# Will this change to a Trainium2 kernel pass its check?

The kernel runs 3 model parts in a row (qwen306, citri, f5) on the 8 cores of one Trainium2 chip. It is written with Tile and Bass and kept as a source tree under src/, which a build step joins into one file. The check builds it, runs it in the instruction-level simulator with the race detector on, and compares the outputs with a reference. The source before the change passes.

## The change

~~~diff
--- a/src/citri/gate.py
+++ b/src/citri/gate.py
@@ -18,8 +18,9 @@
     n = COLS[b]
     with Section(k, f"citri_gate{b}") as s:
         y = [biased(k, s, b, half) for half in range(2)]
-        s.sp.need(y[0])
-        k.stream.pump(s, fill)
+        if fill:
+            s.sp.need(y[0])
+            k.stream.pump(s, fill)
         half = s.dve(nc.vector.tensor_scalar(out=t["lsh"][:, b, :], in0=c.span(f"ls{b}"), scalar1=0.5, scalar2=None, op0=ALU.mult))
         if b == 0:
             y = [blank_outside(k, s, y[i], 3 * i) for i in range(2)]
--- a/src/citri/mix.py
+++ b/src/citri/mix.py
@@ -11,8 +11,7 @@
     for i in range(10 * part, 10 * part + 10):
         m = s.dve(k.nc.vector.tensor_scalar(out=k.t[f"dg{b}"][:, i, :], in0=k.consts.ident[:], scalar1=k.consts.col(f"taps{b}", i), scalar2=None, op0=ALU.mult))
     s.ends_at(m, k.t[f"dg{b}"], k.consts.cols[1], k.consts.ident)
-def mix(k, b, x):
-    block(k, b)
+def sums(k, x):
     x.all_gather((k.t["parts"][:], k.t["part"][:], "R p f -> S p R f"))
 def y_of(k, b, i, n):
     at = (COLS[b] + 1) * (i // 3)
--- a/src/citri/output.py
+++ b/src/citri/output.py
@@ -3,13 +3,16 @@
 from src.citri.config import CT
 from src.common.mm import turn_blocks
 from src.common.order import Section
+from src.qwen306.config import PIECES
 ACT = mybir.ActivationFunctionType
 def own_rows(k):
-    nc, t, c, ar, y0 = k.nc, k.t, k.consts, k.arena, k.q["y0all"]
+    nc, t, c, ar = k.nc, k.t, k.consts, k.arena
     with Section(k, "own_rows") as s:
         turned = s.pe(turn_blocks(s, ar.bank16(6), [t["y1T"][:, i, :] for i in range(CT)]))
-        m = s.act(nc.scalar.copy(y0[:, 0], k.q["y0n"][:]))
-        s.ends_at(m, y0, k.q["y0n"])
+        for i, (c0, c1) in enumerate(PIECES):
+            m = s.act(nc.scalar.copy(k.q[f"y0all{i}"][:, 0], k.q["y0n"][:, c0:c1]))
+            s.ends_at(m, k.q[f"y0all{i}"])
+        s.ends_at(m, k.q["y0n"])
         s.act.need(turned)
         m = s.act(nc.scalar.copy(t["y1all"][0:88, 0], ar.bank16(6)[0:88, 0:768]))
         nc.scalar.preload_act_table(ACT.Exp)
--- a/src/citri/plan.py
+++ b/src/citri/plan.py
@@ -30,7 +30,7 @@
     "diag": (21440, [P, 92], F32),
     "y1T": (21824, [P, 6, 88], BF16),
 }
-IN_RING = {"y1all": (54528, [P, 8, 768], BF16)}
+IN_RING = {"y1all": (33024, [P, 8, 768], BF16)}
 ELSEWHERE = {"cup12": WORK + 36864, "cdown10": WORK + 43008}
 def loads(ins):
     def cut(k):
--- a/src/common/exchange.py
+++ b/src/common/exchange.py
@@ -38,11 +38,13 @@
     def to_zero(self, *moves, sem=0):
         for arm, rank, route in self.arms():
             if not rank:
-                self.cc.wait_entry_barrier(synchronizes=[out[:, 1:] for out, _ in moves])
-            for got, (out, src) in zip(self.cc.sems[sem:], moves):
+                self.cc.wait_entry_barrier(synchronizes=[out[:, 1:] for move in moves for out, _ in move])
+            for got, move in zip(self.cc.sems[sem:], moves):
                 if rank:
-                    self.cc.remote_dma(out[:, rank], src, remote_sem=got, **route(0))
+                    for out, src in move:
+                        self.cc.remote_dma(out[:, rank], src, remote_sem=got, **route(0))
                 else:
                     peers = [logical_to_physical_core_id(arm.logical + r, arm.node_id_4) for r in range(1, 8)]
-                    self.cc.wait_inc(got, sum(route(0, frm=p)["dma_engine_mask"].bit_count() for p in peers), acquire=[out[:, 1:]])
+                    inc = sum(route(0, frm=p)["dma_engine_mask"].bit_count() for p in peers)
+                    self.cc.wait_inc(got, inc * len(move), acquire=[out[:, 1:] for out, _ in move])
 
--- a/src/qwen306/config.py
+++ b/src/qwen306/config.py
@@ -8,4 +8,5 @@
 SCALE = 0.088388348
 A_TILES, B_TILES = (3, 4, 5, 6), (7, 0, 1, 2)
 WARM = 6
+PIECES = (0, 384), (384, 768), (768, 1024)
 
--- a/src/qwen306/output.py
+++ b/src/qwen306/output.py
@@ -1,8 +1,13 @@
 from src.common import kit
+from src.qwen306.config import B_TILES, PIECES
+def rows(k, lo, hi):
+    return [(k.q[f"y0all{i}"][lo:hi], k.q["y0n"][lo:hi, c0:c1]) for i, (c0, c1) in enumerate(PIECES)]
 def store(k):
-    nc, y, out = k.nc, k.q["y0all"], k.outs[0]
+    nc, out = k.nc, k.outs[0]
     with k.tc.If(k.rank(kit.SP) == 0):
-        nc.sync.dma_start(out=out[384:896, :].rearrange("(r t) d -> t r d", t=64), in_=y[0:64])
-        for j, tile in enumerate((7, 0, 1, 2)):
-            nc.sync.dma_start(out=out[128 * tile : 128 * tile + 128, :].rearrange("(r t) d -> t r d", t=16), in_=y[64 + 16 * j : 80 + 16 * j])
+        for i, (c0, c1) in enumerate(PIECES):
+            y = k.q[f"y0all{i}"]
+            nc.sync.dma_start(out=out[384:896, c0:c1].rearrange("(r t) d -> t r d", t=64), in_=y[0:64])
+            for j, tile in enumerate(B_TILES):
+                nc.sync.dma_start(out=out[128 * tile : 128 * tile + 128, c0:c1].rearrange("(r t) d -> t r d", t=16), in_=y[64 + 16 * j : 80 + 16 * j])
 
--- a/src/qwen306/plan.py
+++ b/src/qwen306/plan.py
@@ -1,5 +1,5 @@
 from src.common.arena import BF16, F32, P
-from src.qwen306.config import GROUPS
+from src.qwen306.config import GROUPS, PIECES
 QKV = (("q", 0, 256), ("k", 256, 128), ("v", 384, 128))
 TABLE = {
     **{f"xin{i}": (2048 * i, [P, 1024], BF16) for i in range(8)},
@@ -40,7 +40,7 @@
     "y0T": (31232, [P, 8, 128], BF16),
     "y0n": (33280, [P, 1024], BF16),
 }
-IN_RING = {"y0all": (33024, [P, 8, 1024], BF16)}
+IN_RING = {f"y0all{i}": (at, [P, 8, c1 - c0], BF16) for i, (at, (c0, c1)) in enumerate(zip((54528, 60672, 122112), PIECES))}
 def loads(ins):
     def cut(k):
         return lambda t: t[:].rearrange("p (k n) -> p k n", k=k)
--- a/src/schedule.py
+++ b/src/schedule.py
@@ -2,7 +2,7 @@
 from src.citri import halo
 from src.citri import plan as cplan
 from src.citri.gate import gate
-from src.citri.mix import mix
+from src.citri.mix import block, sums
 from src.common.arena import KEEP
 from src.common.exchange import exchange
 from src.common.kit import ACT, DVE, SP
@@ -53,33 +53,36 @@
 def citri(k):
     t, f = k.t, k.f
     with exchange(k, t["parts"][:]) as x:
-        mix(k, 0, x)
-    gate(k, 0, "fup2", lambda s: setup.condition(k, s))
+        block(k, 0)
+        sums(k, x)
+    gate(k, 0, "fup3", lambda s: setup.condition(k, s))
     mod = (f["mod"][:].rearrange("p (r f) -> p r f", r=8), f["modS"][:], "R p f -> S p R f")
     entry = [(f[f"hA{i}"][:].rearrange("p r k t -> p r (k t)"), f[f"hS{i}"][:].rearrange("p k t -> p (k t)"), "R p f -> S p R f") for i in range(2)]
     entry.append((f["rsA"][:], f["rsS"][:], "R p f -> S p R f"))
-    with exchange(k, t["parts"][:], *(out for out, _, _ in (mod, *entry)), sems=5) as x:
+    y0 = [qwen_output.rows(k, lo, lo + 64) for lo in (0, 64)]
+    with exchange(k, t["parts"][:], *(out for out, _, _ in (mod, *entry)), *(out[:, 1:] for half in y0 for out, _ in half), sems=7) as x:
         x.all_gather(mod, sem=1)
-        mix(k, 1, x)
-        gate(k, 1, "fdown0", lambda s: setup.prepare(k, s), lambda s, i, ready: setup.mean(k, s, i, ready))
+        block(k, 1)
+        x.to_zero(y0[0], sem=5)
+        sums(k, x)
+        x.to_zero(y0[1], sem=6)
+        gate(k, 1, None, lambda s: setup.prepare(k, s), lambda s, i, ready: setup.mean(k, s, i, ready))
         f5_attention.centre(k)
         x.gather_each(*entry[:2], sem=2)
         f5_attention.norm(k)
         x.gather_each(entry[2], sem=4, wait=True)
         citri_output.own_rows(k)
 def f5(k):
-    f = k.f
-    y1, y0a, y0b = ((y, y[:, 0]) for y in (k.t["y1all"][0:88], k.q["y0all"][0:64], k.q["y0all"][64:128]))
-    with exchange(k, f["mA"][:], y1[0][:, 1:], y0a[0][:, 1:], sems=3) as x:
-        x.to_zero(y1, y0a, sem=1)
+    f, y1 = k.f, k.t["y1all"][0:88]
+    with exchange(k, f["mA"][:], y1[:, 1:], sems=2) as x:
+        x.to_zero([(y1, y1[:, 0])], sem=1)
         f5_attention.attention(k)
         x.all_to_all([(f["mA"][:], f["mS"][:])], "R p S t -> S p R t")
     parts = [(f[f"y2all{i}"][:], f[f"y2all{i}"][:, 0]) for i in range(PARTS)]
-    with exchange(k, y0b[0][:, 1:], *(out[:, 1:] for out, _ in parts), stream="out", sems=1 + PARTS) as x:
-        x.to_zero(y0b)
+    with exchange(k, *(out[:, 1:] for out, _ in parts), stream="out", sems=PARTS) as x:
         f5_mlp.mlp(k)
         citri_output.store(k)
         qwen_output.store(k)
-        x.to_zero(*parts, sem=1)
+        x.to_zero(*([part] for part in parts))
     f5_output.store(k)
 
~~~

## Review

The diff moves the y0 gather into the second citri exchange in src/schedule.py, splits y0all into three tiles and moves y1all. What order do the phases run in, and where are the weight chunks pumped and the arena tiles planned in src/schedule.py?

~~~text
$ cat -n src/schedule.py | sed -n '1,80p'
1	from src.citri import output as citri_output
2	from src.citri import halo
3	from src.citri import plan as cplan
4	from src.citri.gate import gate
5	from src.citri.mix import mix
6	from src.common.arena import KEEP
7	from src.common.exchange import exchange
8	from src.common.kit import ACT, DVE, SP
9	from src.f5 import attention as f5_attention
10	from src.f5 import mlp as f5_mlp
11	from src.f5 import output as f5_output
12	from src.f5 import plan as fplan
13	from src.f5 import setup
14	from src.f5.config import PARTS
15	from src.qwen306 import mlp as qmlp
16	from src.qwen306 import output as qwen_output
17	from src.qwen306 import plan as qplan
18	from src.qwen306.attention import Woven
19	from src.qwen306.oproj import own_x
20	from src.qwen306.start import start, vectors
21	def plans(k):
22	    plan = k.arena.plan
23	    k.q = plan(qplan.TABLE, "q") | plan(qplan.IN_RING, "q", 0)
24	    k.t = plan(cplan.TABLE, "c") | plan(cplan.IN_RING, "c", 0)
25	    k.f = plan(fplan.TABLE, "f") | plan(fplan.KEPT, "f", KEEP)
26	    k.stream.plan(qplan.loads(k.ins))
27	    k.stream.plan(cplan.loads(k.ins), cplan.ELSEWHERE)
28	    k.stream.plan(fplan.loads(k.ins))
29	def run(k):
30	    plans(k)
31	    qwen(k)
32	    citri(k)
33	    f5(k)
34	def qwen(k):
35	    q = k.q
36	    start(k)
37	    own_x(k)
38	    k.stream.fill("down2")
39	    vectors(k)
40	    k.stream.fill("cup00")
41	    woven = Woven(k)
42	    for half, stage in (("B", woven.first), ("A", woven.rest)):
43	        with exchange(k, q[f"mixR{half}"][:]) as x:
44	            stage()
45	            x.all_to_all([tuple(q[f"mix{side}{half}"][:].rearrange("p r h t -> p r (h t)") for side in "RS")], "R p S f -> S p R f")
46	    for engines in ((DVE,), (SP, ACT)):
47	        k.rank(*engines)
48	    qmlp.own_pass(k)
49	    with exchange(k, q["partR0"][:], q["partR1"][:], k.t["eA"][:], sems=3) as x:
50	        qmlp.partner_pass(k, x)
51	        qmlp.finish(k, "fwo0")
52	        halo.gather(k, x, 2)
53	def citri(k):
54	    t, f = k.t, k.f
55	    with exchange(k, t["parts"][:]) as x:
56	        mix(k, 0, x)
57	    gate(k, 0, "fup2", lambda s: setup.condition(k, s))
58	    mod = (f["mod"][:].rearrange("p (r f) -> p r f", r=8), f["modS"][:], "R p f -> S p R f")
59	    entry = [(f[f"hA{i}"][:].rearrange("p r k t -> p r (k t)"), f[f"hS{i}"][:].rearrange("p k t -> p (k t)"), "R p f -> S p R f") for i in range(2)]
60	    entry.append((f["rsA"][:], f["rsS"][:], "R p f -> S p R f"))
61	    with exchange(k, t["parts"][:], *(out for out, _, _ in (mod, *entry)), sems=5) as x:
62	        x.all_gather(mod, sem=1)
63	        mix(k, 1, x)
64	        gate(k, 1, "fdown0", lambda s: setup.prepare(k, s), lambda s, i, ready: setup.mean(k, s, i, ready))
65	        f5_attention.centre(k)
66	        x.gather_each(*entry[:2], sem=2)
67	        f5_attention.norm(k)
68	        x.gather_each(entry[2], sem=4, wait=True)
69	        citri_output.own_rows(k)
70	def f5(k):
71	    f = k.f
72	    y1, y0a, y0b = ((y, y[:, 0]) for y in (k.t["y1all"][0:88], k.q["y0all"][0:64], k.q["y0all"][64:128]))
73	    with exchange(k, f["mA"][:], y1[0][:, 1:], y0a[0][:, 1:], sems=3) as x:
74	        x.to_zero(y1, y0a, sem=1)
75	        f5_attention.attention(k)
76	        x.all_to_all([(f["mA"][:], f["mS"][:])], "R p S t -> S p R t")
77	    parts = [(f[f"y2all{i}"][:], f[f"y2all{i}"][:, 0]) for i in range(PARTS)]
78	    with exchange(k, y0b[0][:, 1:], *(out[:, 1:] for out, _ in parts), stream="out", sems=1 + PARTS) as x:
79	        x.to_zero(y0b)
80	        f5_mlp.mlp(k)
~~~

Lines 29 to 33 give the phase order; lines 53 to 80 show that the old y0 transfers began in f5, after own_rows, and the two gate calls there pump up to fup2 and fdown0; the tiles are planned through k.arena.plan and k.stream.plan at lines 21 to 28. How does src/common/exchange.py, which the diff edits, declare semaphores and barriers?

~~~text
$ cat -n src/common/exchange.py | sed -n '1,80p'
1	from contextlib import contextmanager
2	from concourse import mybir
3	from concourse.replica_groups import CoreAddress, get_dma_mask_from_physical, logical_to_physical_core_id
4	ALL = [list(range(8))]
5	@contextmanager
6	def exchange(k, *outs, stream=None, sems=1):
7	    with k.tc.collective(replica_groups=ALL, shared_outs=list(outs), sems=sems, stream=stream, alternate_barrier_sems=True) as cc:
8	        yield Group(k, cc)
9	class Group:
10	    def __init__(self, k, cc):
11	        self.k, self.cc = k, cc
12	    def all_to_all(self, pairs, pattern, sem=0):
13	        inc = sum(self.cc.remote_dma_broadcast_einops(out, src, remote_sem=self.cc.sems[sem], rearrange=pattern) for out, src in pairs)
14	        self.cc.wait_inc(self.cc.sems[sem], inc, acquire=[out for out, _ in pairs])
15	    def all_gather(self, *moves, sem=0):
16	        inc = sum(self.cc.remote_dma_broadcast_einops(out, src, remote_sem=self.cc.sems[sem], repeat=pattern) for out, src, pattern in moves)
17	        self.cc.wait_inc(self.cc.sems[sem], inc, acquire=[out for out, _, _ in moves])
18	    def gather_each(self, *moves, sem=0, wait=False):
19	        for got, (out, src, pattern) in zip(self.cc.sems[sem:], moves):
20	            inc = self.cc.remote_dma_broadcast_einops(out, src, remote_sem=got, repeat=pattern)
21	            self.cc.wait_inc(got, inc, acquire=[out], block_collective=wait and out is moves[-1][0])
22	    def arms(self):
23	        for arm in self.k.tc.SwitchCoreId([mybir.EngineType.Pool]):
24	            rank, me = arm.logical % 8, arm.pa.phys
25	            def route(to, frm=me, arm=arm, rank=rank):
26	                phys = logical_to_physical_core_id(arm.logical - rank + to, arm.node_id_4)
27	                at = CoreAddress.from_physical(phys)
28	                return dict(pid=at.pnc, routing_id=at.rid, dma_engine_mask=get_dma_mask_from_physical(frm, phys))
29	            yield arm, rank, route
30	    def to_partner(self, *moves):
31	        for _, rank, route in self.arms():
32	            way = route(rank ^ 1)
33	            for sem, (out, src) in zip(self.cc.sems, moves):
34	                self.cc.remote_dma(out, src, remote_sem=sem, **way)
35	            got = way["dma_engine_mask"].bit_count()
36	        for sem, (out, _) in zip(self.cc.sems, moves):
37	            self.cc.wait_inc(sem, got, acquire=[out])
38	    def to_zero(self, *moves, sem=0):
39	        for arm, rank, route in self.arms():
40	            if not rank:
41	                self.cc.wait_entry_barrier(synchronizes=[out[:, 1:] for out, _ in moves])
42	            for got, (out, src) in zip(self.cc.sems[sem:], moves):
43	                if rank:
44	                    self.cc.remote_dma(out[:, rank], src, remote_sem=got, **route(0))
45	                else:
46	                    peers = [logical_to_physical_core_id(arm.logical + r, arm.node_id_4) for r in range(1, 8)]
47	                    self.cc.wait_inc(got, sum(route(0, frm=p)["dma_engine_mask"].bit_count() for p in peers), acquire=[out[:, 1:]])
~~~

Lines 38 to 47 show one count per semaphore summed over seven peers, with wait_entry_barrier called on rank 0 alone; the changed code calls to_zero twice in one exchange. How does src/common/stream.py place chunks, and what does pump or fill wait for?

~~~text
$ cat -n src/common/stream.py | sed -n '1,80p'
1	from src.common.arena import BF16, P, RING
2	from src.common.order import Section
3	SEMS = 12
4	class Item:
5	    def __init__(self, name, cols, parts):
6	        self.name, self.cols, self.parts = name, cols, parts
7	        self.at = self.t = self.sem = self.mark = self.section = self.freed = None
8	class Stream:
9	    def __init__(self, kit):
10	        self.kit = kit
11	        self.sems = [kit.tc.alloc_semaphore(f"ring{i}") for i in range(SEMS)]
12	        self.items, self.order, self.issued, self.head = {}, [], 0, 0
13	    def plan(self, loads, elsewhere={}):
14	        for name, cols, parts in loads:
15	            self.items[name] = item = Item(name, cols, parts)
16	            item.at, item.sem = elsewhere.get(name), self.sems[len(self.order) % SEMS]
17	            if item.at is None:
18	                item.at = self.head if self.head + 2 * cols <= RING else 0
19	                self.head = item.at + (2 * cols + 31) // 32 * 32
20	            item.t = self.kit.arena.at(f"w_{name}", [P, cols], BF16, item.at)
21	            self.order.append(item)
22	    def overwritten(self, item):
23	        end = item.at + 2 * item.cols
24	        return [o for o in self.order[: self.order.index(item)] if o.at < end and item.at < o.at + 2 * o.cols]
25	    def fill(self, last):
26	        with Section(self.kit, f"stream_{last}") as s:
27	            self.pump(s, last)
28	    def pump(self, s, last, engine=None):
29	        while self.issued < len(self.order):
30	            item = self.order[self.issued]
31	            self.issued += 1
32	            for before in self.overwritten(item):
33	                assert before.freed, f"{item.name} would overwrite {before.name}, still in use"
34	                if before.freed[0] is s:
35	                    s.sp.need(before.freed[1])
36	            for view, src in item.parts:
37	                item.mark = s.dma(item.sem, view(item.t), src, engine)
38	            item.section = s
39	            s.ends_at(item.mark, item.t)
40	            if item.name == last:
41	                return item
42	    def use(self, s, name):
43	        item = self.items[name]
44	        assert item.section is not None, f"{name} is not loaded yet"
45	        return item, (item.mark if item.section is s else None)
46	    def free(self, s, name, mark):
47	        self.items[name].freed = (s, mark)
48	        s.ends_at(mark, self.items[name].t)
~~~

The diff moves y0all to 54528, 60672 and 122112 and y1all to 33024, and shifts the gate 0 pump to fup3. Which lines of src/ set the plan offsets, the ring base, RING, KEEP, WORK, and name the chunks that pump and fill reach?

~~~text
$ grep -rnE 'RING|KEEP|WORK|KEPT|\.pump\(|\.fill\(|ELSEWHERE|fup|fdown|fwo|y0all|y1all|y2all|y0n' src
src/citri/output.py:8:    nc, t, c, ar, y0 = k.nc, k.t, k.consts, k.arena, k.q["y0all"]
src/citri/output.py:11:        m = s.act(nc.scalar.copy(y0[:, 0], k.q["y0n"][:]))
src/citri/output.py:12:        s.ends_at(m, y0, k.q["y0n"])
src/citri/output.py:14:        m = s.act(nc.scalar.copy(t["y1all"][0:88, 0], ar.bank16(6)[0:88, 0:768]))
src/citri/output.py:16:        s.ends_at(m, t["y1all"], ar.psum[3])
src/citri/output.py:22:            nc.sync.dma_start(out=out[first : first + 8 * n, :].rearrange("(r t) d -> t r d", t=n), in_=t["y1all"][slot : slot + n])
src/citri/gate.py:22:        k.stream.pump(s, fill)
src/citri/plan.py:2:from src.common.arena import BF16, F32, P, WORK
src/citri/plan.py:33:IN_RING = {"y1all": (54528, [P, 8, 768], BF16)}
src/citri/plan.py:34:ELSEWHERE = {"cup12": WORK + 36864, "cdown10": WORK + 43008}
src/schedule.py:6:from src.common.arena import KEEP
src/schedule.py:23:    k.q = plan(qplan.TABLE, "q") | plan(qplan.IN_RING, "q", 0)
src/schedule.py:24:    k.t = plan(cplan.TABLE, "c") | plan(cplan.IN_RING, "c", 0)
src/schedule.py:25:    k.f = plan(fplan.TABLE, "f") | plan(fplan.KEPT, "f", KEEP)
src/schedule.py:27:    k.stream.plan(cplan.loads(k.ins), cplan.ELSEWHERE)
src/schedule.py:38:    k.stream.fill("down2")
src/schedule.py:40:    k.stream.fill("cup00")
src/schedule.py:51:        qmlp.finish(k, "fwo0")
src/schedule.py:57:    gate(k, 0, "fup2", lambda s: setup.condition(k, s))
src/schedule.py:64:        gate(k, 1, "fdown0", lambda s: setup.prepare(k, s), lambda s, i, ready: setup.mean(k, s, i, ready))
src/schedule.py:72:    y1, y0a, y0b = ((y, y[:, 0]) for y in (k.t["y1all"][0:88], k.q["y0all"][0:64], k.q["y0all"][64:128]))
src/schedule.py:77:    parts = [(f[f"y2all{i}"][:], f[f"y2all{i}"][:, 0]) for i in range(PARTS)]
src/qwen306/output.py:3:    nc, y, out = k.nc, k.q["y0all"], k.outs[0]
src/qwen306/start.py:11:        k.stream.pump(s, "wq")
src/qwen306/start.py:12:        k.stream.pump(s, "wv", nc.scalar)
src/qwen306/start.py:26:    k.stream.fill("wo3")
src/qwen306/mlp.py:65:            k.stream.pump(s, "cdown10")
src/qwen306/mlp.py:82:        k.stream.pump(s, "cse1")
src/qwen306/mlp.py:112:        k.stream.pump(s, fill)
src/qwen306/mlp.py:120:        out = s.act(nc.scalar.copy(q["y0n"][:], ar.bank16(0)))
src/qwen306/mlp.py:125:        s.ends_at(out, q["y0n"], ar.psum[0])
src/qwen306/plan.py:41:    "y0n": (33280, [P, 1024], BF16),
src/qwen306/plan.py:43:IN_RING = {"y0all": (33024, [P, 8, 1024], BF16)}
src/common/arena.py:4:RING = 126 * 1024
src/common/arena.py:5:KEEP = RING
src/common/arena.py:6:WORK = KEEP + 8192
src/common/arena.py:14:        self.warm = self.at("warm", [P, 512], BF16, KEEP + 4480)
src/common/arena.py:24:    def plan(self, table, prefix, base=WORK):
src/common/stream.py:1:from src.common.arena import BF16, P, RING
src/common/stream.py:18:                item.at = self.head if self.head + 2 * cols <= RING else 0
(67 lines in all)
~~~

RING is 129024 bytes and stream.py places each chunk that ELSEWHERE does not name at head in 32-byte steps or at 0; overwritten compares stream items only, so pinned tiles such as y0all0 to y0all2 and y1all are outside its assertion. The fup3 chunk of the diff is planned through fplan.loads at schedule.py line 28. Which f5 chunks and sizes are in it, and which f5 tiles does its plan file place?

~~~text
$ cat -n src/f5/plan.py | sed -n '1,75p'
1	from src.common.arena import BF16, F32, P
2	from src.f5.config import PARTS, WIDE
3	KEPT = {
4	    "turn": (5504, [P, P], BF16),
5	    "cosT": (6144, [P, 512], BF16),
6	    "sinT": (7168, [P, 512], BF16),
7	}
8	TABLE = {
9	    "cnat": (74240, [P, 2, 4, 32], BF16),
10	    "c32": (66048, [32, 2, 512], BF16),
11	    "spread": (68096, [32, P], BF16),
12	    "th": (58880, [P, 8], F32),
13	    "sc16": (58912, [P, 8], BF16),
14	    "modS": (58944, [P, 6], F32),
15	    "mod": (58976, [P, 48], F32),
16	    "mod1": (59168, [P, 16], F32),
17	    "mb": (59232, [P, 16], F32),
18	    "bias": (59296, [P, 3], F32),
19	    "rs": (59328, [P, 1], F32),
20	    "sh16": (59360, [P, 8], BF16),
21	    "wt": (59392, [P, 384], F32),
22	    "xb": (0, [P, 8, 64], F32),
23	    "cen": (2048, [P, 8, 64], F32),
24	    "nrm": (4096, [P, 8, 64], F32),
25	    "sq": (6144, [P, 8, 64], BF16),
26	    **{f"hS{i}": (7168 + 384 * i, [P, 3, 64], BF16) for i in range(2)},
27	    "rsS": (7936, [P, 64], F32),
28	    "rsA": (2048, [P, 8, 64], F32),
29	    **{f"hA{i}": (22880 + 3072 * i, [P, 8, 3, 64], BF16) for i in range(2)},
30	    "qn": (36864, [P, 3, 512], F32),
31	    "qb": (16384, [P, 3, 512], BF16),
32	    "t1": (59392, [P, 2, 512], BF16),
33	    "t2": (61440, [P, 2, 512], BF16),
34	    "qkT": (63488, [P, 2, 512], BF16),
35	    "V": (65536, [P, 4, 128], BF16),
36	    "dg": (70912, [P, 64], F32),
37	    **{f"prob{i}": (20480 + 2048 * i, [P, 2, 512], BF16) for i in range(2)},
38	    "probT": (24576, [P, 2, 1024], BF16),
39	    "stat": (28672, [P, 32], F32),
40	    "mS": (28800, [P, 8, 64], BF16),
41	    "mA": (29824, [P, 8, 64], BF16),
42	    "x2": (30848, [P, 8, 64], F32),
43	    "h2": (66816, [P, 8, 64], BF16),
44	    "hid": (67840, [P, 16, 64], BF16),
45	    "y2T": (69888, [P, 8, 64], BF16),
46	    "x16": (71168, [P, 8, 64], BF16),
47	    **{f"y2all{i}": (36864 + 4096 * i, [64, 8, WIDE], BF16) for i in range(PARTS)},
48	}
49	def loads(ins):
50	    def cut(k, a=0, b=None):
51	        return lambda t: t[:].rearrange("p (k n) -> p k n", k=k)[:, :, a:b]
52	    def rows(w):
53	        return w.rearrange("(k p) n -> p k n", p=P)
54	    out = [(f"fmod{j}", 3072, [(cut(4), rows(ins["f5_w_mod"][512 * j : 512 * (j + 1), :]))]) for j in range(2)]
55	    out.append(("fqkv", 3072, [(cut(8, 128 * j, 128 * (j + 1)), rows(ins[f"f5_w_{n}"])) for j, n in enumerate("qkv")]))
56	    out += [(f"fwo{j}", 4096, [(cut(4), rows(ins["f5_w_o"][512 * j : 512 * (j + 1), :]))]) for j in range(2)]
57	    out += [(f"fup{j}", 4096, [(cut(8), rows(ins["f5_w_up"][:, 512 * j : 512 * (j + 1)]))]) for j in range(4)]
58	    out += [(f"fdown{j}", 4096, [(cut(4), rows(ins["f5_w_down"][512 * j : 512 * (j + 1), :]))]) for j in range(4)]
59	    return out
~~~

The f5 part of the ring follows the citri part, whose IN_RING and ELSEWHERE the diff shows. What sizes and order do the citri chunks have, and where do the citri tiles lie?

~~~text
$ cat -n src/citri/plan.py | sed -n '1,65p'
1	from src.citri.config import EDGE
2	from src.common.arena import BF16, F32, P, WORK
3	TABLE = {
4	    "dg0": (53760, [P, 30, 128], BF16),
5	    "dg1": (61440, [P, 30, 128], BF16),
6	    "xc0": (4096, [P, 6, 96], BF16),
7	    **{f"xc1{i}": (5248 + 192 * i, [P, 96], BF16) for i in range(6)},
8	    "eS": (6400, [P, 2, EDGE], BF16),
9	    "eA": (49152, [P, 12, 2, EDGE], BF16),
10	    "pre0": (8576, [P, 4, 92], F32),
11	    "cen": (10784, [P, 6, 92], F32),
12	    "sq": (35328, [P, 6, 128], BF16),
13	    "pre1": (14112, [P, 4, 92], F32),
14	    "bias": (15616, [P, 12], F32),
15	    "mean": (15680, [P, 92], F32),
16	    "rstd": (10048, [P, 92], F32),
17	    "h": (70080, [P, 6, 94], BF16),
18	    "hid": (71264, [P, 12, 94], BF16),
19	    "yb": (16384, [P, 6, 92], F32),
20	    "x1": (18592, [P, 6, 92], F32),
21	    "sums": (20800, [P, 3, 12], F32),
22	    "part": (20992, [P, 6], F32),
23	    "parts": (21024, [P, 8, 6], F32),
24	    "pool": (21216, [P, 6], F32),
25	    "pool16": (21248, [P, 6], BF16),
26	    "z16": (21280, [P, 1], BF16),
27	    "gate": (21312, [P, 6], F32),
28	    "lsh": (21344, [P, 2, 6], F32),
29	    "rs": (21408, [P, 1], F32),
30	    "diag": (21440, [P, 92], F32),
31	    "y1T": (21824, [P, 6, 88], BF16),
32	}
33	IN_RING = {"y1all": (54528, [P, 8, 768], BF16)}
34	ELSEWHERE = {"cup12": WORK + 36864, "cdown10": WORK + 43008}
35	def loads(ins):
36	    def cut(k):
37	        return lambda t: t[:, 0:3072].rearrange("p (k n) -> p k n", k=k)
38	    def rows(w):
39	        return w.rearrange("(k p) n -> p k n", p=P)
40	    out = []
41	    for b in (0, 1):
42	        for j in range(3):
43	            out.append((f"cup{b}{j}", 3072, [(cut(6), rows(ins[f"citri_w_up{b}"][:, 512 * j : 512 * (j + 1)]))]))
44	        for j in range(3):
45	            out.append((f"cdown{b}{j}", 3072, [(cut(4), rows(ins[f"citri_w_down{b}"][512 * j : 512 * (j + 1), :]))]))
46	        out.append((f"cse{b}", 1344, [
47	            (lambda t: t[:, 0:576].rearrange("p (k n) -> p k n", k=6), rows(ins[f"citri_w_sq{b}"])),
48	            (lambda t: t[0:96, 576:1344], ins[f"citri_w_ex{b}"][:, :]),
49	        ]))
50	    return out
~~~

The ring head at the first citri chunk depends on the qwen chunks before it. What sizes do they have, and where do y0n and its neighbours in the qwen TABLE lie?

~~~text
$ cat -n src/qwen306/plan.py | sed -n '1,70p'
1	from src.common.arena import BF16, F32, P
2	from src.qwen306.config import GROUPS
3	QKV = (("q", 0, 256), ("k", 256, 128), ("v", 384, 128))
4	TABLE = {
5	    **{f"xin{i}": (2048 * i, [P, 1024], BF16) for i in range(8)},
6	    "xT": (66048, [P, 4, 8, 128], BF16),
7	    "ropeA": (20480, [P, 8, 2, 128], BF16),
8	    "ropeB": (24576, [P, 8, 2, 128], BF16),
9	    "cos": (32768, [P, 8, 64], BF16),
10	    "sin": (33792, [P, 8, 64], BF16),
11	    "gain": (35840, [P, 256], BF16),
12	    "ga16": (36352, [P, 8], BF16),
13	    "ga": (36384, [P, 8], F32),
14	    "qk": (36864, [P, 2, 384], BF16),
15	    "t1": (38400, [P, 2, 384], BF16),
16	    "t2": (39936, [P, 2, 384], BF16),
17	    "rop": (41472, [P, 2, 384], BF16),
18	    "junkx0": (43008, [P, 1024], BF16),
19	    "junkx1": (16384, [P, 1024], BF16),
20	    "junk": (28672, [P, 2, 384], BF16),
21	    "stat": (45056, [P, 128], F32),
22	    "qkT": (45568, [P, 3, 1024], BF16),
23	    "V": (51712, [P, 8, 128], BF16),
24	    **{f"prob{i}": (4096 * i, [P, 2, 1024], BF16) for i in range(2)},
25	    "probT": (8192, [P, 2, 2048], BF16),
26	    **{f"mix{side}{half}": (at, [P, 8, 2, 64], BF16)
27	       for side, half, at in (("S", "A", 53760), ("S", "B", 55808), ("R", "A", 57856), ("R", "B", 59904))},
28	    "xo": (61952, [P, 1024], BF16),
29	    "xoT": (64000, [P, 8, 128], BF16),
30	    "x2T": (0, [P, 8, 128], F32),
31	    "sqT": (16384, [P, 8, 128], BF16),
32	    "h2T": (18432, [P, 8, 128], BF16),
33	    "hidO": (20480, [P, 12, 128], BF16),
34	    "hidP": (23552, [P, 12, 128], BF16),
35	    "h2P": (8576, [P, 8, 128], BF16),
36	    "h2S": (14720, [P, 8, 128], BF16),
37	    **{f"part{side}{i}": (at + 3072 * i, [P, (6, 2)[i], 128], F32) for side, at in (("S", 10624), ("R", 70144)) for i in range(2)},
38	    "sil": (26624, [P, 2, 512], F32),
39	    "rb": (30720, [P, 128], F32),
40	    "y0T": (31232, [P, 8, 128], BF16),
41	    "y0n": (33280, [P, 1024], BF16),
42	}
43	IN_RING = {"y0all": (33024, [P, 8, 1024], BF16)}
44	def loads(ins):
45	    def cut(k):
46	        return lambda t: t[:].rearrange("p (k n) -> p k n", k=k)
47	    def rows(w):
48	        return w.rearrange("(k p) n -> p k n", p=P)
49	    out = [(f"w{w}", 8 * n, [(cut(8), ins[f"qwen306_w_{w}"].rearrange("(p k) n -> p k n", k=8))]) for w, _, n in QKV]
50	    for j in range(4):
51	        out.append((f"wo{j}", 4096, [(cut(4), rows(ins["qwen306_w_o"][512 * j : 512 * (j + 1), :]))]))
52	    for j in range(GROUPS):
53	        for w in ("gate", "up"):
54	            out.append((f"{w}{j}", 4096, [(cut(8), rows(ins[f"qwen306_w_{w}"][:, 512 * j : 512 * (j + 1)]))]))
55	    for j in range(GROUPS):
56	        out.append((f"down{j}", 4096, [(cut(4), rows(ins["qwen306_w_down"][512 * j : 512 * (j + 1), :]))]))
57	    return out
~~~

With 6144 bytes per chunk, fmod0 at 54528 and fmod1 at 60672 would coincide with y0all0 and y0all1, given GROUPS of 3 (likely). Hazards: a late fmod read against remote y0 writes; fup3 over cup00 and cup01; y0all2 over cup01; y1all over cup10, cup11, cdown11; fdown0 unpumped; repeated entry waits; y0 counts. Which setup phase of the diff reads fmod?

~~~text
$ cat -n src/f5/setup.py | sed -n '25,100p'
25	        m = s.dve(nc.vector.tensor_copy(f[n][:], ar.bank(7)))
26	    s.ends_at(turn, f["turn"])
27	    s.ends_at(m, f["spread"], f["cnat"], f["c32"], f["cosT"], f["sinT"], ar.psum[3])
28	def silu_cond(k, s):
29	    nc, f, cond = k.nc, k.f, k.consts.span("f5_cond")
30	    m = s.act(nc.scalar.activation(f["th"][:], cond, ACT.Tanh, scale=0.5))
31	    s.dve.need(m)
32	    m = s.dve(nc.vector.scalar_tensor_tensor(out=f["th"][:], in0=f["th"][:], scalar=1.0, in1=cond, op0=ALU.add, op1=ALU.mult))
33	    s.dve.need(m)
34	    m = s.dve(nc.vector.tensor_scalar(out=f["sc16"][:], in0=f["th"][:], scalar1=0.5, scalar2=None, op0=ALU.mult))
35	    s.ends_at(m, f["th"], f["sc16"], k.consts.cols[2])
36	    return m
37	def modulate(k, s, bank, ready):
38	    f = k.f
39	    s.pe.need(ready)
40	    w = [k.stream.use(s, f"fmod{j}") for j in range(2)]
41	    s.pe.need(*[loaded for _, loaded in w])
42	    for i in range(6):
43	        m = chain(s, k.arena.bank(bank)[:, i : i + 1], [(cols(blocks(w[kk // 4][0].t, 4)[:, kk % 4, :], i), f["sc16"][:, kk : kk + 1]) for kk in range(KT)])
44	    last = s.pe(m)
45	    for j in range(2):
46	        k.stream.free(s, f"fmod{j}", last)
47	    s.ends_at(last, f["sc16"])
48	    return last
49	def condition(k, s):
50	    done = modulate(k, s, 5, silu_cond(k, s))
51	    def keep():
52	        s.dve.need(done)
53	        m = s.dve(k.nc.vector.tensor_tensor(out=k.f["modS"][:], in0=k.arena.bank(5)[:, 0:6], in1=k.consts.span("f5_b_mod"), op=ALU.add))
54	        s.ends_at(m, k.f["modS"], k.consts.cols[2], k.arena.psum[2])
55	    return keep
56	def derived(k, s):
57	    nc, f, c = k.nc, k.f, k.consts
58	    for j, (scale, gate, bias) in enumerate(((SCALE_A, GATE_A, "f5_b_o"), (SCALE_M, GATE_M, "f5_b_down"))):
59	        nc.vector.tensor_scalar(out=f["mod1"][:, 8 * j : 8 * j + 8], in0=f["mod"][:, 8 * scale : 8 * scale + 8], scalar1=1.0, scalar2=None, op0=ALU.add)
60	        m = s.dve(nc.vector.tensor_tensor(out=f["mb"][:, 8 * j : 8 * j + 8], in0=f["mod"][:, 8 * gate : 8 * gate + 8], in1=c.span(bias), op=ALU.mult))
61	    s.ends_at(m, f["mod"], f["mod1"], f["mb"], c.cols[2])
62	    return m
63	def prepare(k, s):
64	    nc, f, c = k.nc, k.f, k.consts
65	    item, loaded = k.stream.use(s, "fqkv")
66	    w, acc = blocks(item.t, KT), k.arena.bank(3)
67	    sh = s.dve(nc.vector.tensor_copy(f["sh16"][:], f["mod"][:, 8 * SHIFT_A : 8 * SHIFT_A + 8]))
68	    s.pe.need(loaded, sh)
69	    for j in range(3):
70	        m = chain(s, acc[:, j : j + 1], [(cols(w[:, kk, :], j), f["sh16"][:, kk : kk + 1]) for kk in range(KT)])
71	    shifted = s.pe(m)
72	    s.dve.need(derived(k, s), shifted)
73	    for j, (n, scale) in enumerate((("q", 1.0), ("k", SCALE), ("v", 1.0))):
74	        m = s.dve(nc.vector.tensor_scalar(out=f["bias"][:, j : j + 1], in0=acc[:, j : j + 1], scalar1=c.col(f"f5_b_{n}"), scalar2=scale, op0=ALU.add, op1=ALU.mult))
75	    s.ends_at(m, f["bias"], k.arena.psum[1], c.cols[2])
76	    s.ends_at(shifted, f["sh16"], item.t)
77	def scale_weights(k, s):
78	    nc, f, m = k.nc, k.f, None
79	    item = k.stream.use(s, "fqkv")[0]
80	    w, gain = blocks(item.t, KT), lambda i: f["mod1"][:, i : i + 1]
81	    for i in range(6):
82	        if i < 2:
83	            s.dve.need(m)
84	            m = s.dve(nc.vector.tensor_scalar(out=f["wt"][:], in0=w[:, i + 6, :], scalar1=gain(i + 6), scalar2=None, op0=ALU.mult))
85	            s.dve.need(m)
86	            m = s.dve(nc.vector.scalar_tensor_tensor(out=w[:, i, :], in0=w[:, i, :], scalar=gain(i), in1=f["wt"][:], op0=ALU.mult, op1=ALU.add))
87	        else:
88	            m = s.dve(nc.vector.tensor_scalar(out=w[:, i, :], in0=w[:, i, :], scalar1=gain(i), scalar2=None, op0=ALU.mult))
89	    s.ends_at(m, item.t, f["wt"], f["mod1"])
90	def mean(k, s, i, ready):
91	    s.pe.need(ready)
92	    for again in range(1 + (i < 2)):
93	        m = k.nc.tensor.matmul(k.arena.bank(2)[:, 0:64], k.consts.ones[:], k.t["y1T"][:, i, 0:64], start=i + again == 0, stop=i == 5)
94	    s.ends_at(s.pe(m), k.arena.psum[1], k.consts.ones)
~~~

Which lines of src/ free or use each stream chunk, and set GROUPS?

~~~text
$ grep -rnE 'stream\.(use|free|pump|fill)\(|GROUPS =|PARTS =|WIDE =|"fmod|weights\(' src
src/citri/mix.py:53:        items = [k.stream.use(s, f"cup{b}{g}") for g in range(3)]
src/citri/mix.py:103:        downs = [k.stream.use(s, f"cdown{b}{j}") for j in range(3)]
src/citri/mix.py:121:            k.stream.free(s, f"cup{b}{j}", up[j])
src/citri/mix.py:122:            k.stream.free(s, f"cdown{b}{j}", done)
src/citri/config.py:4:WIDE = 96
src/citri/gate.py:22:        k.stream.pump(s, fill)
src/citri/gate.py:31:        w, _ = k.stream.use(s, f"cse{b}")
src/citri/gate.py:59:        k.stream.free(s, f"cse{b}", last)
src/schedule.py:38:    k.stream.fill("down2")
src/schedule.py:40:    k.stream.fill("cup00")
src/qwen306/config.py:6:GROUPS = HID // 512
src/qwen306/start.py:11:        k.stream.pump(s, "wq")
src/qwen306/start.py:12:        k.stream.pump(s, "wv", nc.scalar)
src/qwen306/start.py:26:    k.stream.fill("wo3")
src/qwen306/mlp.py:21:            item, loaded = k.stream.use(s, f"{w}{j}")
src/qwen306/mlp.py:30:                k.stream.free(s, f"{w}{j}", done[-1])
src/qwen306/mlp.py:52:    item = [k.stream.use(s, f"down{j}") for j in range(GROUPS)]
src/qwen306/mlp.py:65:            k.stream.pump(s, "cdown10")
src/qwen306/mlp.py:82:        k.stream.pump(s, "cse1")
src/qwen306/mlp.py:112:        k.stream.pump(s, fill)
src/qwen306/mlp.py:114:            k.stream.free(s, f"down{j}", last)
src/qwen306/qkv.py:13:        self.w, self.scaled = {n: k.stream.use(s, f"w{n}")[0].t for n, _, _ in QKV}, {}
src/qwen306/qkv.py:19:            self.scale_weights()
src/qwen306/qkv.py:55:    def scale_weights(self):
src/qwen306/qkv.py:133:            self.k.stream.free(s, f"w{name}", self.pe_q[7])
src/qwen306/oproj.py:23:    need = [k.stream.use(s, f"wo{j}") for j in range(4)]
src/qwen306/oproj.py:45:        k.stream.free(s, f"wo{j}", heads)
src/f5/config.py:7:PARTS, WIDE = 4, 256
src/f5/mlp.py:13:        wo = [k.stream.use(s, f"fwo{j}") for j in range(2)]
src/f5/mlp.py:30:            k.stream.free(s, f"fwo{j}", last)
src/f5/mlp.py:40:                item, loaded = k.stream.use(s, f"fup{2 * g + i // 4}")
src/f5/mlp.py:48:        downs = [k.stream.use(s, f"fdown{j}") for j in range(4)]
src/f5/mlp.py:71:            k.stream.free(s, f"fup{j}", up)
src/f5/mlp.py:72:            k.stream.free(s, f"fdown{j}", last)
src/f5/setup.py:40:    w = [k.stream.use(s, f"fmod{j}") for j in range(2)]
src/f5/setup.py:46:        k.stream.free(s, f"fmod{j}", last)
src/f5/setup.py:65:    item, loaded = k.stream.use(s, "fqkv")
src/f5/setup.py:77:def scale_weights(k, s):
src/f5/setup.py:79:    item = k.stream.use(s, "fqkv")[0]
src/f5/plan.py:54:    out = [(f"fmod{j}", 3072, [(cut(4), rows(ins["f5_w_mod"][512 * j : 512 * (j + 1), :]))]) for j in range(2)]
(44 lines in all)
~~~

The diff calls wait_entry_barrier and wait_inc with lists of outputs, and remote_dma once per piece, in one exchange. Where does the library define wait_inc and the shared_outs of the collective context?

~~~text
$ grep -rnE 'def (wait_entry_barrier|remote_dma|wait_inc|collective|remote_dma_broadcast_einops|_.*barrier.*)\(|shared_outs|synchronizes' lib/concourse
(library or docs, not printed)
~~~

Lines 37 to 65 answer that modulate on PE reads fmod0 and fmod1, inside condition (in gate 0, schedule.py line 57); prepare reads fqkv, likely 66816 to 72960, beyond y0all1. The listing frees cup and cdown in mix.py. With 12 ring semaphores, fup3 (item 38) shares one with cdown10 (item 26). How does Section, imported by stream.py, order DMA counts and tiles?

~~~text
$ cat -n src/common/order.py | sed -n '1,80p'
1	from typing import NamedTuple
2	class Mark(NamedTuple):
3	    lane: object
4	    n: int
5	class Lane:
6	    def __init__(self, engine, sem):
7	        self.engine, self.sem, self.n, self.seen = engine, sem, 0, {}
8	    def __call__(self, inst):
9	        inst.then_inc(self.sem, 1)
10	        self.n += 1
11	        return Mark(self, self.n)
12	    def need(self, *marks):
13	        for m in marks:
14	            if m is not None and self.seen.get(m.lane, 0) < m.n:
15	                self.engine.wait_ge(m.lane.sem, m.n)
16	                self.seen[m.lane] = m.n
17	class Section:
18	    def __init__(self, kit, name):
19	        self.kit, self.name, nc = kit, name, kit.nc
20	        self.pe = Lane(nc.tensor, kit.sems["pe"])
21	        self.act = Lane(nc.scalar, kit.sems["act"])
22	        self.dve = Lane(nc.vector, kit.sems["dve"])
23	        self.pool = Lane(nc.gpsimd, kit.sems["pool"])
24	        self.sp = Lane(nc.sync, kit.sems["sp"])
25	        self.dmas, self.ends, self.done = {}, {}, {}
26	    def __enter__(self):
27	        self.guard = self.kit.tc.tile_critical(name=self.name, done=self.done)
28	        self.guard.__enter__()
29	        return self
30	    def dma(self, sem, out, in_, engine=None):
31	        lane = self.dmas.setdefault(id(sem), Lane(None, sem))
32	        (engine or self.kit.nc.sync).dma_start(out=out, in_=in_).then_inc(sem, 16)
33	        lane.n += 16
34	        return Mark(lane, lane.n)
35	    def ends_at(self, mark, *tensors):
36	        for t in tensors:
37	            self.ends[id(t)] = (t, mark)
38	    def __exit__(self, *exc):
39	        if exc[0] is None:
40	            for t, mark in self.ends.values():
41	                self.done.setdefault((mark.lane.sem, mark.n), []).append(t[:])
42	            for lane in (self.pe, self.act, self.dve, self.pool, self.sp, *self.dmas.values()):
43	                if lane.n:
44	                    self.done.setdefault((lane.sem, lane.n), [])
45	        return self.guard.__exit__(*exc)
~~~

order.py counts marks per Section and passes whole tiles to tile_critical; its lines do not show how counts restart, so the fup3 and cdown10 semaphore stays partly open. The grep in lib/concourse pointed to the shared_outs field at tile.py line 692 and wait_inc at 727. What does wait_inc acquire and block?

~~~text
$ cat -n lib/concourse/tile.py | sed -n '676,755p'
(library or docs, not printed)
~~~

The lines show that wait_inc on a semaphore of the exchange that is not a kept one, without block_collective, executes nothing itself: what this core later reads or writes in the buffers of acquire is held until the data has arrived, as are some other writes that the docstring lists. What shared_outs orders at entry they did not show, so that point is open. The question is whether the changed kernel passes when the check runs.

## Verdict

1. The change sends y0 in the second citri exchange, as three column pieces, moves y1all, and pumps fup3 in gate 0. fdown0 is left to a later pump, whose line was not read.
2. Memory (stream.py:13-21 and the plan files; GROUPS 3, as fill("down2") suggests): fmod0 54528-60672 and fmod1 60672-66816 match y0all0 and y0all1; fqkv starts at 66816, so prepare is clear. y0all2 is 122112-126208: fup3 ends at 122112, and cup01 (120832-126976) is freed in mix.py. fdown3 ends at 32768, below y1all at 33024-45312; the cup1 and cdown1 chunks there are freed in mix.py, before own_rows.
3. fmod is last read in gate 0 (setup.py:43-49). The remote y0 writes belong to the next exchange, whose shared_outs name y0all. That its entry barrier waits for those reads is likely, not read.
4. Counts: each half has its own semaphore, 5 or 6. Each peer sends three pieces with the same mask, and inc * len(move) matches.
5. Order: the wait_inc calls of to_zero are on the exchange's own semaphores, not kept ones, and without block_collective, so they execute nothing themselves (tile.py:727-755), and to_zero before sums likely closes no cycle. Two to_zero calls in one exchange existed in f5.
6. Open: fup3 (38) and cdown10 (26) share a ring semaphore; Tile's treatment of counts between sections was not read. This weighs most. fup2 and cup12 have the same relation, which suggests safety but does not prove it. A pass is the likeliest result.

Forecast: passes.

## The check

~~~text
tile_stack_qwen306_citri_f5.py: 34 modules, 1760 lines
Relative error of output 0 in the simulator: 3.079e-03
Relative error of output 1 in the simulator: 3.588e-03
Relative error of output 2 in the simulator: 4.451e-03
1 passed
~~~

## What the pass rests on

The kernel passed; the three relative errors do not show why. The safety rests likely on placing the y0 pieces away from the cup1, cdown1 and cse1 chunks, which block 1 and gate 1 still read inside the exchange that now receives y0. How does src/common/arena.py create tiles at fixed offsets, and does it release any?

~~~text
$ cat -n src/common/arena.py | sed -n '1,45p'
1	from concourse import mybir
2	BF16, F32 = mybir.dt.bfloat16, mybir.dt.float32
3	P = 128
4	RING = 126 * 1024
5	KEEP = RING
6	WORK = KEEP + 8192
7	TOTAL = 207 * 1024
8	class Arena:
9	    def __init__(self, nc, stack):
10	        self.nc = nc
11	        self.base = (nc.sbuf_base + 31) // 32 * 32
12	        stack.enter_context(nc.sbuf_tensor("arena", [P, TOTAL], mybir.dt.uint8))
13	        self.placed = {}
14	        self.warm = self.at("warm", [P, 512], BF16, KEEP + 4480)
15	        self.psum = [nc.alloc_psum_tensor(f"pair{i}", [P, 1024], F32) for i in range(4)]
16	    def at(self, name, shape, dtype, offset):
17	        size = 4 if dtype == F32 else 2
18	        for n in shape[1:]:
19	            size *= n
20	        assert offset + size <= TOTAL, (name, offset, size)
21	        t = self.nc.alloc_sbuf_tensor_at(name, list(shape), dtype, offset=self.base + offset)
22	        self.placed[name] = t
23	        return t
24	    def plan(self, table, prefix, base=WORK):
25	        return {n: self.at(f"{prefix}_{n}", shape, dtype, base + off) for n, (off, shape, dtype) in table.items()}
26	    def bank(self, i):
27	        return self.psum[i // 2][:, (i % 2) * 512 : (i % 2 + 1) * 512]
28	    def bank16(self, i):
29	        return self.bank(i).bitcast(BF16)
~~~

In src/citri/gate.py, which engine reads the cse chunk in gate 1?

~~~text
$ cat -n src/citri/gate.py | sed -n '10,66p'
10	def biased(k, s, b, half):
11	    n = COLS[b]
12	    for i in range(3 * half, 3 * half + 3):
13	        m = s.act(k.nc.scalar.activation(k.t["yb"][:, i, 0:n], y_of(k, b, i, n), ACT.Identity, bias=k.consts.col(f"b_down{b}", i)))
14	    s.ends_at(m, k.arena.psum[0], k.arena.psum[1])
15	    return m
16	def gate(k, b, fill, during, behind=None):
17	    nc, t, c, ar = k.nc, k.t, k.consts, k.arena
18	    n = COLS[b]
19	    with Section(k, f"citri_gate{b}") as s:
20	        y = [biased(k, s, b, half) for half in range(2)]
21	        if fill:
22	            s.sp.need(y[0])
23	            k.stream.pump(s, fill)
24	        half = s.dve(nc.vector.tensor_scalar(out=t["lsh"][:, b, :], in0=c.span(f"ls{b}"), scalar1=0.5, scalar2=None, op0=ALU.mult))
25	        if b == 0:
26	            y = [blank_outside(k, s, y[i], 3 * i) for i in range(2)]
27	        keep = during(s)
28	        warm(k, s, WARM["pool"], 4)
29	        total = m = s.dve(nc.vector.tensor_reduce(out=t["pool"][:], in_=t["parts"][:].rearrange("p r f -> p f r"), axis=AX.X, op=ALU.add))
30	        s.dve.need(m)
31	        m = s.dve(nc.vector.scalar_tensor_tensor(out=t["pool16"][:], in0=t["pool"][:], scalar=1.0 / POSITIONS, in1=c.span(f"b_down{b}"), op0=ALU.mult, op1=ALU.add))
32	        w, _ = k.stream.use(s, f"cse{b}")
33	        s.pe.need(m)
34	        z = ar.bank(7)[0:96, 0:1]
35	        s.dve.need(s.pe(chain(s, z, [(cols(w.t, i, 96), t["pool16"][:, i : i + 1]) for i in range(CT)])))
36	        m = s.dve(nc.vector.tensor_scalar(out=t["z16"][0:96, :], in0=z, scalar1=c.col(f"b_sq{b}")[0:96, :], scalar2=0.0, op0=ALU.add, op1=ALU.max))
37	        s.pe.need(m)
38	        for i in range(CT):
39	            m = nc.tensor.matmul(ar.bank(7)[:, 8 + i : 9 + i], w.t[0:96, 576 + 128 * i : 704 + 128 * i], t["z16"][0:96, :], start=True, stop=True)
40	        last = s.pe(m)
41	        warm(k, s, WARM["gate"][b], 4)
42	        s.dve.need(last)
43	        ex = m = s.dve(nc.vector.tensor_tensor(out=t["gate"][:], in0=ar.bank(7)[:, 8:14], in1=c.span(f"b_ex{b}"), op=ALU.add))
44	        s.act.need(m)
45	        m = s.act(nc.scalar.activation(t["gate"][:], t["gate"][:], ACT.Tanh, scale=0.5))
46	        s.dve.need(m, half)
47	        m = s.dve(nc.vector.scalar_tensor_tensor(out=t["gate"][:], in0=t["gate"][:], scalar=1.0, in1=t["lsh"][:, b, :], op0=ALU.add, op1=ALU.mult))
48	        s.dve.need(m, *y)
49	        for fine in (False, True) if b == 0 else (False,):
50	            for i in range(CT):
51	                x = t["xc0"][:, i, 2 : 2 + n] if b == 0 else t["x1"][:, i, 2 : 2 + n]
52	                out = t["x1"][:, i, 0:n] if fine else t[f"xc1{i}"][:, 0:n] if b == 0 else t["y1T"][:, i, :]
53	                x1 = s.dve(nc.vector.scalar_tensor_tensor(out=out, in0=t["yb"][:, i, 0:n], scalar=t["gate"][:, i : i + 1], in1=x, op0=ALU.mult, op1=ALU.add))
54	                if b == 0 and not fine:
55	                    s.ends_at(x1, t[f"xc1{i}"])
56	                if behind:
57	                    behind(s, i, x1)
58	        if keep:
59	            keep()
60	        k.stream.free(s, f"cse{b}", last)
61	        s.ends_at(ex, ar.psum[3])
62	        s.ends_at(x1, *(t[x] for x in ("pool", "pool16", "lsh", "z16", "gate", "yb", "x1")), c.cols[1], c.cols[2])
63	        s.ends_at(x1, t["y1T"] if b else t["xc0"])
64	        s.ends_at(total, t["parts"])
~~~

arena.py lines 21 and 25 show that tiles take fixed offsets without a check on overlap, and gate.py lines 35 and 39 to 40 show PE reading cse1 through w_cse1. No release appears in arena.py. What does the check report when y0all0 starts at 51840, on the bytes of cse1, instead of at 54528?

The offset 54528 of y0all0 starts where cse1 ends. The peers' y0 rows are sent and acquired in program order between block(1) and gate 1, and gate 1 still reads cse1 on PE. At 51840, the columns y0all0[:, 1:] start at 52608 and cover cse1 up to 54528. The kernel should fail because gate 1 on core 0 reads bytes last written through y0all0, while the other seven cores receive no y0 rows there.

~~~diff
--- a/src/qwen306/plan.py
+++ b/src/qwen306/plan.py
@@ -40,7 +40,7 @@
     "y0T": (31232, [P, 8, 128], BF16),
     "y0n": (33280, [P, 1024], BF16),
 }
-IN_RING = {f"y0all{i}": (at, [P, 8, c1 - c0], BF16) for i, (at, (c0, c1)) in enumerate(zip((54528, 60672, 122112), PIECES))}
+IN_RING = {f"y0all{i}": (at, [P, 8, c1 - c0], BF16) for i, (at, (c0, c1)) in enumerate(zip((51840, 60672, 122112), PIECES))}
 def loads(ins):
     def cut(k):
         return lambda t: t[:].rearrange("p (k n) -> p k n", k=k)
~~~

The build should succeed and the run should stop on worker 1 in the PE matmuls of citri_gate1, with a message that the read of w_cse1 is potentially conflicting with y0all0: a bad read, likely not a deadlock.

~~~text
tile_stack_qwen306_citri_f5.py: 34 modules, 1760 lines
E   concourse.bass_interp.WorkerFailure: Worker process crashed during simulation: 1 (exit code 1)
E   Worker 1 raised RuntimeError: Attempt to read data for sbuf tensor timed_kernel/w_cse1_275 (id: 186) accessed memory that's potentially conflicting with
E     - timed_kernel/q_y0all0_161 (debug: Some(OpDebugInfo(OpDebugInfoData { op_name: None, tensorizer_id: None, filename: Some("tile_stack_qwen306_citri_f5.py"), lineno: Some(24), bass_funcname: Some("common_arena__Arena.at"), kernel_name: Some("test_tile_stack_qwen306_citri_f5:timed_kernel"), 
E    [len(self.mem_ids) = 199]
E   caused by RuntimeError: in instruction I-7959: OpDebugInfo(OpDebugInfoData { op_name: None, tensorizer_id: None, filename: Some("tile_stack_qwen306_citri_f5.py"), lineno: Some(278), bass_funcname: Some("common_mm__chain"), kernel_name: Some("test_tile_stack_qwen306_citri_f5:timed_kernel"), 
1 failed
~~~

## Why

In src/qwen306/plan.py the change puts y0all0 at 54528, where chunk cse1 ends by the ring arithmetic of src/common/stream.py with GROUPS at 3. In src/schedule.py the y0 transfers now stand before gate 1, where src/citri/gate.py still reads cse1 on PE. The changed kernel passed. With y0all0 alone moved to 51840, worker 1 raised on a read of w_cse1 whose memory potentially conflicts with q_y0all0. That run bears out this one placement; no run isolates the other two pieces, y1all, the entry barrier, the counts on semaphores 5 and 6, or the ring semaphore that fup3 shares with cdown10. In these runs, with y0 received ahead of gate 1, y0all0 on bytes of cse1 failed and y0all0 clear of them passed; the source before the change received y0 after gate 1 and passed.

Read before the verdict: src/schedule.py:1-80, src/common/exchange.py:1-80, src/common/stream.py:1-80, src/f5/plan.py:1-75, src/citri/plan.py:1-65, src/qwen306/plan.py:1-70, src/f5/setup.py:25-100, src/common/order.py:1-80, lib/concourse/tile.py:676-755.
